# Will this change to a Trainium2 kernel pass its check?

The kernel runs 4 model parts in a row (deberta, vae, musicgen, opt350) on the 8 cores of one Trainium2 chip. It is written with Tile and Bass and kept as a source tree under src/, which a build step joins into one file. The check builds it, runs it in the instruction-level simulator with the race detector on, and compares the outputs with a reference. The source before the change passes.

## The change

~~~diff
--- a/src/deberta/attention.py
+++ b/src/deberta/attention.py
@@ -1,6 +1,7 @@
 from concourse import mybir
 from src.common.gemm import backwards
 from src.deberta.config import HEADS, TOKENS
+from src.deberta.qkv import keep_values, value_pairs
 ALU, ACT = mybir.AluOpType, mybir.ActivationFunctionType
 LOWEST = -3.0e38
 UNITS = 5 * HEADS
@@ -50,6 +51,8 @@
     def turn(self, u):
         if u < UNITS:
             self.pe.after(self.act, self.at["exp"][u])
+        if u == 0:
+            self.pe.after(self.act, max(self.at.pop(("v", 6)), self.at.pop(("v", 7))))
         if u > 0:
             self.pe.after(self.dve, max(self.at["keep_a"].get(u - 1, 0), self.at["send"].get(u - 4, 0)))
         if u < UNITS:
@@ -71,6 +74,14 @@
         self.pe.after(self.dve, self.at["out"][u])
         ps = self.arena.bank_bf(6)[p0:128, 512:640]
         self.at["turn_out"][u] = self.pe.up(self.nc.tensor.transpose(ps, self.d.mix[:, i, c0:c0 + 128 - p0], self.k.consts.eye[:]))
+    def values(self, i, bank):
+        ps = self.arena.bank(bank)[:, 0:384]
+        if ("v", bank) in self.at:
+            self.pe.after(self.act, self.at["v", bank])
+        for out, lhsT, rhs, start, stop in value_pairs(self.d, i, ps):
+            mm = self.nc.tensor.matmul(out, lhsT, rhs, start=start, stop=stop)
+        self.act.after(self.pe, self.pe.up(mm))
+        self.at["v", bank] = self.act.up(keep_values(self.nc.scalar.copy, self.d, i, ps))
     def keep_a(self, u):
         self.dve.after(self.pe, self.at["turn_out"].get(u - 3, self.at["turn_a"][u]))
         if u > 1:
@@ -113,6 +124,11 @@
         live = lambda back: 0 <= n - back < UNITS
         if live(-1):
             self.score(n + 1)
+        if n == 0:
+            self.values(4, 6)
+            self.values(6, 7)
+        if n == 1:
+            self.values(8, 6)
         if live(0):
             self.top(n)
             self.negate(n)
@@ -139,7 +155,8 @@
         s.dve.last(d.mixA, d.mix, d.b, *d.s, *d.pT, *d.win, d.small, psum)
         s.act.last(*d.s, *d.p, *d.pT, d.small, psum)
         s.pool.last(d.small)
-        s.pe.last(*d.qT, *d.kT, *d.p, *d.pT, d.v, d.mix, k.consts.eye, psum)
+        s.pe.last(*d.qT, *d.kT, *d.p, *d.pT, d.v, d.mix, d.xT, d.w_qkv[2], k.consts.eye, psum)
+        s.act.last(d.v)
     send_early()
     with k.sections.open("d_attend_end") as s:
         a.enter(s)
--- a/src/deberta/qkv.py
+++ b/src/deberta/qkv.py
@@ -4,6 +4,13 @@
 from src.deberta.config import DIM, KB, QUERIES, TOKENS
 ALU, ACT = mybir.AluOpType, mybir.ActivationFunctionType
 CHUNKS = ((0, 512), (512, 1024), (1024, 1280))
+def value_pairs(d, i, ps):
+    for j in range(2):
+        for a in range(KB):
+            lhsT = d.xT[:, a, 128 * (i + j):128 * (i + j) + 128]
+            yield ps[:, 192 * j:192 * j + 192], lhsT, d.w_qkv[2][:, a, :], a == 0, a == KB - 1
+def keep_values(copy, d, i, ps):
+    return copy(d.v[:, i:i + 2, :], ps.rearrange("p (n c) -> p n c", c=192))
 class Project:
     def __init__(self, k, d, s):
         self.k, self.d, self.s, self.nc = k, d, s, k.nc
@@ -52,14 +59,8 @@
             d.kT[half][0:rows, c0:c1], ps[0:rows], ACT.Identity, bias=d.b[0:rows, 3 * half + 1:3 * half + 2])
         self.group(c1 - c0, needs, pairs, keep, self.act)
     def values(self, i):
-        d, heads = self.d, lambda t: t.rearrange("p (n c) -> p n c", c=192)
-        def pairs(ps):
-            for j in range(2):
-                for a in range(KB):
-                    lhsT = d.xT[:, a, 128 * (i + j):128 * (i + j) + 128]
-                    yield heads(ps)[:, j, :], lhsT, d.w_qkv[2][:, a, :], a == 0, a == KB - 1
-        keep = lambda ps: self.nc.vector.tensor_copy(d.v[:, i:i + 2, :], heads(ps))
-        self.group(384, [self.kept[i], self.kept[i + 1]], pairs, keep, self.dve)
+        keep = lambda ps: keep_values(self.nc.vector.tensor_copy, self.d, i, ps)
+        self.group(384, [self.kept[i], self.kept[i + 1]], lambda ps: value_pairs(self.d, i, ps), keep, self.dve)
     def queries(self, half, c0, c1, needs):
         d, rows = self.d, 128 - 64 * half
         w = d.w_qkv[0][:, :, 128 * half:128 * half + rows]
@@ -88,9 +89,7 @@
         p.turn(6)
         p.keys(1, 0)
         p.turn(7)
-        p.values(4)
         p.turn(8)
-        p.values(6)
         p.turn(9)
         p.keys(0, 1)
         for steps, n in (p.kept[i] for i in (7, 9)):
@@ -98,7 +97,6 @@
         p.dve.after(p.dve)
         picked = p.pick()
         p.keys(1, 1)
-        p.values(8)
         p.keys(0, 2)
         p.keys(1, 2)
         for half in range(2):
--- a/src/opt350/layer.py
+++ b/src/opt350/layer.py
@@ -1,14 +1,15 @@
 from src.common.exchange import Exchange
 from src.opt350 import tail
-def load(k, o):
-    for n, t in (("k", o.k_past), ("v", o.v_past)):
-        source = k.ins[f"opt350_{n}_past"][:, :, :, :].rearrange("(g i) h (n l) e -> g n i h (l e)", g=2, l=2)
-        k.stream.load(t, *((t[64 * g:64 * g + 64], source[g]) for g in range(2)))
-    k.stream.load(o.w["o"], (o.w["o"][:], k.ins["opt350_w_o"][:, :]))
-    for n in ("q", "k", "v", "up"):
-        k.stream.rows(o.w[n], k.ins["opt350_w_" + n][:, :])
-def load_down(k, o):
-    k.stream.rows(o.w["down"], k.ins["opt350_w_down"][:, :])
+def load(k, o, *names):
+    for n in names:
+        if n in ("k_past", "v_past"):
+            t = getattr(o, n)
+            source = k.ins["opt350_" + n][:, :, :, :].rearrange("(g i) h (n l) e -> g n i h (l e)", g=2, l=2)
+            k.stream.load(t, *((t[64 * g:64 * g + 64], source[g]) for g in range(2)))
+        elif n == "o":
+            k.stream.load(o.w["o"], (o.w["o"][:], k.ins["opt350_w_o"][:, :]))
+        else:
+            k.stream.rows(o.w[n], k.ins["opt350_w_" + n][:, :])
 def run(k, o, prepare_ride, ride):
     flat = [part[:].rearrange("p a t -> p (a t)") for part in o.part]
     with Exchange(k, [o.got[0][:], o.got[1][:], ride[0]], 3) as x:
--- a/src/schedule.py
+++ b/src/schedule.py
@@ -42,10 +42,24 @@
     return Params(k, layer, vectors, PARAMS + 512 * slot, k.side)
 def between(k, m, o):
     musicgen.load(k, m, "down")
-    opt350.load(k, o)
+    opt350.load(k, o, "k_past")
     k.consts.cast()
     for p in (k.vp, k.mp, k.op):
         p.turn(7)
+def beside_vae(k, d, e, m, o):
+    def first():
+        ffn.turn_back(k, d)
+        k.stream.hold(e.norms[0].got[:])
+        opt350.load(k, o, "v_past")
+    def second():
+        embed.keys_of_memory(k, m)
+        k.stream.hold(e.norms[1].got[:])
+        opt350.load(k, o, "q", "k", "v", "o")
+    def third():
+        opt_attention.turn_keys(k, o)
+        k.stream.hold(e.norms[2].got[:])
+        opt350.load(k, o, "up")
+    return first, second, third, lambda: opt350.load(k, o, "down")
 def run(tc, ins, outs):
     with ExitStack() as stack:
         stack.enter_context(tc.manual_schedule())
@@ -73,10 +87,7 @@
         k.mp = params(k, "m", "musicgen_", MUSICGEN_VECTORS, 2)
         k.op = params(k, "o", "opt350_", OPT_VECTORS, 3)
         deberta.feed_forward(k, d, lambda: musicgen.load(k, m, "mem", "co", "up"), lambda: between(k, m, o))
-        vae.run(k, e, d.y0T, lambda: ffn.turn_back(k, d))
-        opt350.load_down(k, o)
-        embed.keys_of_memory(k, m)
-        opt_attention.turn_keys(k, o)
+        vae.run(k, e, d.y0T, beside_vae(k, d, e, m, o))
         only = dict(cond=nc.sync.partition_id() == 0)
         stores = [lambda: deberta.store_output(k, d, only), lambda: vae_attention.store_output(k, e, only)]
         musicgen.run(k, m, e.rows, o.xT, [vae_attention.home(e), deberta.home(d)], stores)
--- a/src/vae/attention.py
+++ b/src/vae/attention.py
@@ -29,7 +29,7 @@
 def keys(k, v):
     nc, g, psum = k.nc, v.norms[2], k.arena.psum
     with k.sections.open("v_keys") as s:
-        keep_warm(k, 6, 18)
+        keep_warm(k, 6, 4)
         done = groupnorm.combine(k, s, v, 2, k.vp.span("g_at", KB), k.vp.span("b_at", KB))
         keep_warm(k, 6, 8)
         ready = []
--- a/src/vae/conv.py
+++ b/src/vae/conv.py
@@ -28,7 +28,7 @@
     gain, bias = (k.vp.span(name + "_r" + str(n + 1), KB) for name in ("g", "b"))
     with k.sections.open(f"v_conv{n}") as s:
         pe, act, dve = s.pe, s.act, s.dve
-        keep_warm(k, 6, 18)
+        keep_warm(k, 6, 18 if n == 0 else 6)
         done = groupnorm.combine(k, s, v, n, gain, bias)
         edges.pick(k, s, v, g)
         act.after(dve, done)
--- a/src/vae/layer.py
+++ b/src/vae/layer.py
@@ -9,18 +9,20 @@
             k.stream.load(w, (w[:], k.ins["vae_w_" + n][:, :, :].rearrange("j (a p) c -> p j a c", p=128)))
         else:
             k.stream.rows(v.w[n], k.ins["vae_w_" + n][:, :])
-def run(k, v, y0T, beside_first):
+def run(k, v, y0T, beside):
     got = [g.got for g in v.norms]
     with Exchange(k, [got[0][:], got[1][:], got[2][:], v.got_k[:], v.got_v[:], v.rows[:]], 6) as x:
         conv.prepare(k, v)
         conv.first_stats(k, v, y0T)
         x.gather(0, got[0][:], v.norms[0].pay[:])
         tables.load(k, tables.SILU)
-        beside_first()
+        beside[0]()
         conv.first(k, v, y0T)
         x.gather(1, got[1][:], v.norms[1].pay[:])
+        beside[1]()
         conv.second(k, v, y0T)
         x.gather(2, got[2][:, :, 0:STATS], v.norms[2].pay[:, 0:STATS])
+        beside[2]()
         attention.keys(k, v)
         x.gather(3, v.got_k[:].rearrange("p r b t -> p r (b t)"), v.kT[:].rearrange("p b t -> p (b t)"), hold=True)
         attention.values(k, v)
@@ -28,4 +30,5 @@
         attention.queries(k, v)
         attention.attend(k, v)
         x.hand_over(5, v.rows[:], v.odd[:])
+        beside[3]()
 
~~~

## Review

The diff moves three value groups from the projection into the attention loop of src/deberta/attention.py on banks 6 and 7. The question for this file, opened because the first hunks lie in it: which instructions use banks 6 and 7, and which waits order them?

~~~text
$ cat -n src/deberta/attention.py | sed -n '1,80p'
1	from concourse import mybir
2	from src.common.gemm import backwards
3	from src.deberta.config import HEADS, TOKENS
4	ALU, ACT = mybir.AluOpType, mybir.ActivationFunctionType
5	LOWEST = -3.0e38
6	UNITS = 5 * HEADS
7	EARLY = 3
8	STEPS = ("score", "top", "neg", "exp", "turn_a", "turn_b", "keep_a", "keep_b", "mix", "out", "turn_out", "send")
9	class Attention:
10	    def __init__(self, k, d):
11	        self.k, self.d, self.nc, self.arena = k, d, k.nc, k.arena
12	        self.at = {name: {} for name in STEPS}
13	    def enter(self, s):
14	        self.pe, self.act, self.dve, self.pool = s.pe, s.act, s.dve, s.pool
15	        self.at = {name: dict.fromkeys(steps, 0) for name, steps in self.at.items()}
16	    def scores(self, u):
17	        return self.arena.bank(3 * (u % 2), 3)
18	    def score(self, u):
19	        h, i = divmod(u, 5)
20	        p0 = 64 * (h % 2)
21	        qT, kT = self.d.qT[h // 2][p0:p0 + 64, 128 * i:128 * i + 128], self.d.kT[h // 2][p0:p0 + 64, :]
22	        if u > 1:
23	            self.pe.after(self.dve, self.at["top"][u - 2])
24	        if u > 5:
25	            self.pe.after(self.dve, self.at["out"][u - 6])
26	        for c0, c1 in ((0, 512), (512, 1024), (1024, 1280)):
27	            mm = self.nc.tensor.matmul(self.scores(u)[:, c0:c1], qT, kT[:, c0:c1], start=True, stop=True)
28	        self.at["score"][u] = self.pe.up(mm)
29	    def top(self, u):
30	        d, (h, i) = self.d, divmod(u, 5)
31	        self.dve.after(self.pe, self.at["mix"][u - 4] if u > 3 else self.at["score"][u])
32	        if u > 1:
33	            self.dve.after(self.act, self.at["exp"][u - 2])
34	        win = d.win[h][:, 1024 - 256 * i:1024 - 256 * i + TOKENS]
35	        self.at["top"][u] = self.dve.up(self.nc.vector.tensor_tensor_reduce(
36	            d.s[u % 2][:], self.scores(u)[:, 0:TOKENS], win, 1.0, LOWEST, ALU.add, ALU.max, d.small[:, u, 0:1]))
37	    def negate(self, u):
38	        small = self.d.small
39	        self.pool.after(self.dve, self.at["top"][u])
40	        self.at["neg"][u] = self.pool.up(self.nc.gpsimd.tensor_scalar(small[:, u, 1:2], small[:, u, 0:1], -1.0, None, ALU.mult))
41	    def exp(self, u):
42	        d = self.d
43	        self.act.after(self.pool, self.at["neg"][u])
44	        if u > 1:
45	            self.act.after(self.pe, self.at["turn_b"][u - 2])
46	        self.at["exp"][u] = self.act.up(self.nc.scalar.activation(
47	            d.p[u % 2][:], d.s[u % 2][:], ACT.Exp, bias=d.small[:, u, 1:2], accum_out=d.small[:, u, 2:3]))
48	    def turned(self, bank, n):
49	        return self.arena.bank_bf(bank)[:, 0:128 * n].rearrange("p (a t) -> p a t", t=128)
50	    def turn(self, u):
51	        if u < UNITS:
52	            self.pe.after(self.act, self.at["exp"][u])
53	        if u > 0:
54	            self.pe.after(self.dve, max(self.at["keep_a"].get(u - 1, 0), self.at["send"].get(u - 4, 0)))
55	        if u < UNITS:
56	            self.turn_blocks(u, "turn_a", self.turned(6, EARLY), 0)
57	        if u >= 8:
58	            self.turn_out(u - 3)
59	        if u < UNITS:
60	            if u > 0:
61	                self.pe.after(self.act, self.at["keep_b"][u - 1])
62	            self.turn_blocks(u, "turn_b", self.turned(7, 10 - EARLY), EARLY)
63	    def turn_blocks(self, u, name, ps, first):
64	        for r in range(ps.shape[1]):
65	            block = self.d.p[u % 2][:, 128 * (first + r):128 * (first + r) + 128]
66	            mm = self.nc.tensor.transpose(ps[:, r, :], block, self.k.consts.eye[:])
67	        self.at[name][u] = self.pe.up(mm)
68	    def turn_out(self, u):
69	        h, i = divmod(u, 5)
70	        c0, p0 = (0, 0) if h == 1 else (128, 64)
71	        self.pe.after(self.dve, self.at["out"][u])
72	        ps = self.arena.bank_bf(6)[p0:128, 512:640]
73	        self.at["turn_out"][u] = self.pe.up(self.nc.tensor.transpose(ps, self.d.mix[:, i, c0:c0 + 128 - p0], self.k.consts.eye[:]))
74	    def keep_a(self, u):
75	        self.dve.after(self.pe, self.at["turn_out"].get(u - 3, self.at["turn_a"][u]))
76	        if u > 1:
77	            self.dve.after(self.pe, self.at["mix"][u - 2])
78	        self.at["keep_a"][u] = self.dve.up(self.nc.vector.tensor_copy(self.d.pT[u % 2][:, 0:EARLY, :], self.turned(6, EARLY)))
79	    def keep_b(self, u):
80	        self.act.after(self.pe, self.at["turn_b"][u])
~~~

Lines 54 to 62 show pe waiting for keep_a and keep_b before it reuses banks 6 and 7, and line 15 rebuilds every entry of at with dict.fromkeys, which would fail on the plain counts stored under ("v", bank). The rest of the file should show: at which n do turn(0) and mix(0) come, and where does the second section enter?

~~~text
$ cat -n src/deberta/attention.py | sed -n '80,158p'
80	        self.act.after(self.pe, self.at["turn_b"][u])
81	        if u > 1:
82	            self.act.after(self.pe, self.at["mix"][u - 2])
83	        self.at["keep_b"][u] = self.act.up(self.nc.scalar.copy(self.d.pT[u % 2][:, EARLY:10, :], self.turned(7, 10 - EARLY)))
84	    def mix(self, u):
85	        d, h = self.d, u // 5
86	        self.pe.after(self.dve, self.at["keep_a"][u])
87	        self.pe.after(self.act, self.at["keep_b"][u])
88	        if u > 3:
89	            self.pe.after(self.dve, self.at["out"][u - 4])
90	        for r in range(10):
91	            mm = self.nc.tensor.matmul(self.mixed(u), d.pT[u % 2][:, r, :], d.v[:, r, 64 * h:64 * h + 64], start=r == 0, stop=r == 9)
92	        self.at["mix"][u] = self.pe.up(mm)
93	    def mixed(self, u):
94	        return self.scores(u)[:, TOKENS:TOKENS + 64]
95	    def out(self, u):
96	        d, (h, i) = self.d, divmod(u, 5)
97	        inv = d.small[:, u, 3:4]
98	        self.dve.after(self.act, self.at["exp"][u])
99	        self.dve.up(self.nc.vector.reciprocal(inv, d.small[:, u, 2:3]))
100	        self.dve.after(self.pe, self.at["mix"][u])
101	        self.dve.after(self.dve)
102	        self.at["out"][u] = self.dve.up(self.nc.vector.tensor_scalar(d.mix[:, i, 64 * h:64 * h + 64], self.mixed(u), inv, None, ALU.mult))
103	    def send(self, u):
104	        h, i = divmod(u, 5)
105	        rows = slice(0, 128) if h == 1 else slice(64, 128)
106	        ps = backwards(self.arena.bank_bf(6)[rows, 512:640])
107	        to = (self.d.mixA if h == 1 else self.d.mixB)[rows]
108	        to, q = (to[:, :, 0:16], 16) if i == 0 else (to[:, 2 * i - 2:2 * i, 16:80], 64)
109	        self.dve.after(self.pe, self.at["turn_out"][u])
110	        bias = self.d.b[rows, 2:3] if h == 1 else self.d.b[rows, 5:6]
111	        self.at["send"][u] = self.dve.up(self.nc.vector.tensor_scalar(to, ps.rearrange("p (s q) -> p s q", q=q), bias, None, ALU.add))
112	    def tick(self, n):
113	        live = lambda back: 0 <= n - back < UNITS
114	        if live(-1):
115	            self.score(n + 1)
116	        if live(0):
117	            self.top(n)
118	            self.negate(n)
119	        if live(1):
120	            self.exp(n - 1)
121	        if n >= 2:
122	            self.turn(n - 2)
123	        if live(4):
124	            self.out(n - 4)
125	        if live(2):
126	            self.keep_a(n - 2)
127	            self.keep_b(n - 2)
128	        if live(5) and n >= 10:
129	            self.send(n - 5)
130	        if live(3):
131	            self.mix(n - 3)
132	def attend(k, d, send_early):
133	    a, psum = Attention(k, d), k.arena.psum
134	    with k.sections.open("d_attend") as s:
135	        a.enter(s)
136	        a.score(0)
137	        for n in range(UNITS):
138	            a.tick(n)
139	        s.dve.last(d.mixA, d.mix, d.b, *d.s, *d.pT, *d.win, d.small, psum)
140	        s.act.last(*d.s, *d.p, *d.pT, d.small, psum)
141	        s.pool.last(d.small)
142	        s.pe.last(*d.qT, *d.kT, *d.p, *d.pT, d.v, d.mix, k.consts.eye, psum)
143	    send_early()
144	    with k.sections.open("d_attend_end") as s:
145	        a.enter(s)
146	        for n in range(UNITS, UNITS + 5):
147	            a.tick(n)
148	        s.dve.last(d.mixB, d.mix, d.b, *d.pT, d.small, psum)
149	        s.act.last(d.s[0], d.p[0], *d.pT, d.small, psum)
150	        s.pe.last(*d.p, *d.pT, d.v, d.mix, k.consts.eye, psum)
~~~

Lines 113 to 131 put turn(0) at n equal to 2 and mix(0) at n equal to 3, after the values that the diff adds at n 0 and 1; the diff's turn(0) pops both ("v", bank) counts before line 145 rebuilds at. From the diff's loads, xT and w_qkv[2]: which src lines define the stream, hold and last, place the maps, and name these tiles?

~~~text
$ grep -rnE 'class (Stream|Sections?|Arena|Map|Exchange|Lane|Engine|Queue)|def (hold|last|rows|load|gather|hand_over|keep_warm|open|after|turn_keys|turn_back|keys_of_memory|plan|place)\b|w_qkv|\bd\.xT|\.map import|k_past|v_past' src
src/opt350/tail.py:34:        s.pe.last(*(o.w[n] for n in "qkvo"), o.xT, o.q_diag, o.kT, o.qk, o.ones, o.p16, o.new, o.v_past, o.pT, o.mix, k.consts.eye, k.consts.all32, k.arena.psum)
src/opt350/layer.py:3:def load(k, o):
src/opt350/layer.py:4:    for n, t in (("k", o.k_past), ("v", o.v_past)):
src/opt350/plan.py:2:from src.common.map import OPT_DOWN, OPT_TURNED, OPT_WEIGHTS, OPT_WORK
src/opt350/plan.py:11:        self.k_past = at("o_k_past", [128, B // 2, 2, 128], BF, o + 24_576)
src/opt350/plan.py:12:        self.v_past = at("o_v_past", [128, B // 2, 2, 128], BF, o + 30_720)
src/opt350/attention.py:6:def turn_keys(k, o):
src/opt350/attention.py:16:                        block = o.k_past[:, 4 * j + i, h, 64 * l:64 * l + 64]
src/opt350/attention.py:21:        s.pe.last(o.k_past, k.consts.eye, k.arena.psum)
src/opt350/attention.py:74:                    v = o.v_past[rows, i, h, 64 * l:64 * l + 64]
src/deberta/plan.py:2:from src.common.map import DEBERTA_DOWN, DEBERTA_TOKENS, DEBERTA_UP, VAE_WORK
src/deberta/plan.py:15:        self.w_qkv = [at(f"d_w_{n}", [128, KB, 192], BF, o + 2_304 * i) for i, n in enumerate("qkv")]
src/deberta/ffn.py:77:def turn_back(k, d):
src/deberta/load.py:8:        k.stream.rows(d.w_qkv[i], k.ins["deberta_w_" + name][:, :])
src/deberta/qkv.py:20:        out = d.xT[:, :, 128 * i:128 * i + 128]
src/deberta/qkv.py:49:        w = d.w_qkv[1][:, :, 128 * half:128 * half + rows]
src/deberta/qkv.py:50:        pairs = lambda ps: [(ps[0:rows], w[:, a, :], d.xT[:, a, c0:c1], a == 0, a == KB - 1) for a in range(KB)]
src/deberta/qkv.py:59:                    lhsT = d.xT[:, a, 128 * (i + j):128 * (i + j) + 128]
src/deberta/qkv.py:60:                    yield heads(ps)[:, j, :], lhsT, d.w_qkv[2][:, a, :], a == 0, a == KB - 1
src/deberta/qkv.py:65:        w = d.w_qkv[0][:, :, 128 * half:128 * half + rows]
src/deberta/qkv.py:72:        d, part = self.d, [self.d.xT[:].ap[0][0], 128]
src/deberta/qkv.py:73:        view = d.xT[:, :, bass.ds(self.k.parity_v * 128, TOKENS - 128)]
src/deberta/qkv.py:107:        s.pe.last(*d.x, d.xT, d.xqT, *d.w_qkv, k.arena.psum, k.consts.eye)
src/deberta/qkv.py:109:        s.act.last(d.xT, *d.kT, k.arena.psum, d.b)
src/deberta/qkv.py:110:        s.dve.last(d.xT, d.xqT, d.v, *d.qT, d.b, k.arena.psum)
src/deberta/qkv.py:112:    part = [d.xT[:].ap[0][0], 128]
src/deberta/qkv.py:115:        view = d.xT[:, :, bass.ds(start, span)]
src/musicgen/layer.py:3:def load(k, m, *names):
src/musicgen/plan.py:2:from src.common.map import MUSICGEN_DOWN, MUSICGEN_WEIGHTS, MUSICGEN_WORK
src/musicgen/embed.py:3:def keys_of_memory(k, m):
src/vae/edges.py:17:def load(k, v):
src/vae/layer.py:5:def load(k, v, *names):
src/vae/plan.py:2:from src.common.map import EDGES, HOME_1, VAE_WEIGHTS, VAE_WORK
src/schedule.py:5:from src.common.map import PARAMS
src/common/warm.py:1:def keep_warm(k, bank, n):
src/common/section.py:9:    def after(self, other, n=None):
src/common/section.py:12:    def last(self, *tensors):
src/common/section.py:15:class Sections:
src/common/section.py:20:    def open(self, name, dma=()):
src/common/section.py:27:class Section:
(52 lines in all)
~~~

The last grep listed src/common/map.py as imported by four plans, and src/common/section.py for last; it showed no definition of the stream or hold in src. The plans place v_past at o plus 30720. From those lines: at which byte ranges do the opt350 and vae tiles lie, and what are the region bases?

~~~text
$ grep -rnE 'at\(f?"[ov]_|^[A-Z_0-9, ]*(OPT_|VAE_|EDGES|DEBERTA_|HOME_|MUSICGEN_)[A-Z_0-9, ]*=|(OPT|VAE)_(WORK|WEIGHTS|DOWN|TURNED)$|\b[o-z], ?.*= ?(OPT|VAE)_|\b[owh] = (OPT|VAE|HOME|EDGES)' src
src/opt350/plan.py:2:from src.common.map import OPT_DOWN, OPT_TURNED, OPT_WEIGHTS, OPT_WORK
src/opt350/plan.py:6:        at, o = arena.place, OPT_WEIGHTS
src/opt350/plan.py:7:        self.w = {n: at(f"o_w_{n}", [128, KB, 128], BF, o + 2_048 * i) for i, n in enumerate("qkv")}
src/opt350/plan.py:8:        self.w["o"] = at("o_w_o", [128, DIM], BF, o + 6_144)
src/opt350/plan.py:9:        self.w["up"] = at("o_w_up", [128, KB, HID], BF, o + 8_192)
src/opt350/plan.py:10:        self.w["down"] = at("o_w_down", [128, HB, DIM], BF, OPT_DOWN)
src/opt350/plan.py:11:        self.k_past = at("o_k_past", [128, B // 2, 2, 128], BF, o + 24_576)
src/opt350/plan.py:12:        self.v_past = at("o_v_past", [128, B // 2, 2, 128], BF, o + 30_720)
src/opt350/plan.py:13:        self.kT = at("o_kT", [128, B // 2, 2, 128], BF, OPT_TURNED)
src/opt350/plan.py:14:        o = OPT_WORK
src/opt350/plan.py:15:        self.xT = at("o_xT", [128, KB, B], BF, o)
src/opt350/plan.py:16:        self.q = at("o_q", [128, B], F32, o + 384)
src/opt350/plan.py:17:        self.k = at("o_k", [128, B], F32, o + 480)
src/opt350/plan.py:18:        self.v = at("o_v", [128, B], F32, o + 576)
src/opt350/plan.py:19:        self.q_two = at("o_q_two", [128, B, 2], F32, o + 672)
src/opt350/plan.py:20:        self.qk = at("o_qk", [128, B, 2], F32, o + 864)
src/opt350/plan.py:21:        self.q_diag = at("o_q_diag", [128, B, 2 * B], BF, o + 1_056)
src/opt350/plan.py:23:        self.p = at("o_p", [2 * B, PAST + 1], F32, o)
src/opt350/plan.py:24:        self.p16 = at("o_p16", [2 * B, PAST], BF, o + 544)
src/opt350/plan.py:25:        self.pT = at("o_pT", [128, 2, 2 * B], BF, o + 1_216 + 6_912)
src/opt350/plan.py:26:        self.new = at("o_new", [2 * B, B], F32, o + 896)
src/opt350/plan.py:27:        self.small = at("o_small", [128, 4], F32, o + 992)
src/opt350/plan.py:28:        self.ones = at("o_ones", [128, 1], F32, o + 1_024)
src/opt350/plan.py:29:        self.vnew = at("o_vnew", [128, B], F32, o + 1_056)
src/opt350/plan.py:30:        self.mix = at("o_mix", [128, B], BF, o + 1_152)
src/opt350/plan.py:31:        self.part = [at(f"o_part{i}", [128, KB, B], BF, o + 1_216 + 384 * i) for i in range(2)]
src/opt350/plan.py:32:        self.got = [at(f"o_got{i}", [128, 8, KB * B], BF, o + 1_984 + 3_072 * i) for i in range(2)]
src/opt350/plan.py:34:        self.z = at("o_z", [128, KB, B], F32, o)
src/opt350/plan.py:35:        self.work = at("o_work", [128, KB, B], F32, o + 768)
src/opt350/plan.py:36:        self.x1 = at("o_x1", [128, KB, B], F32, o + 1_536)
src/opt350/plan.py:37:        self.sq = at("o_sq", [128, KB, B], BF, o + 2_304)
src/opt350/plan.py:38:        self.zb = at("o_zb", [128, KB, B], BF, OPT_WORK + 2_400)
src/opt350/plan.py:39:        self.x1b = at("o_x1b", [128, KB, B], BF, o + 2_688)
src/opt350/plan.py:40:        self.stat = at("o_stat", [128, B], F32, o + 3_072)
src/opt350/plan.py:41:        self.hid = at("o_hid", [128, HB, B], BF, o + 3_168)
src/opt350/plan.py:42:        self.y = at("o_y", [B, DIM], BF, OPT_WORK)
src/deberta/plan.py:2:from src.common.map import DEBERTA_DOWN, DEBERTA_TOKENS, DEBERTA_UP, VAE_WORK
src/vae/plan.py:2:from src.common.map import EDGES, HOME_1, VAE_WEIGHTS, VAE_WORK
src/vae/plan.py:6:        self.pay = at(f"v_pay{n}", [128, PAY], F32, o)
src/vae/plan.py:7:        self.got = at(f"v_got{n}", [128, 8, PAY], F32, o + 128)
(88 lines in all)
~~~

Those lines placed the opt350 tiles by offset but did not show the region bases or most of the vae tiles, since 88 lines matched. The plans import their bases from src/common, which also holds section.py and warm.py. The question for src/common: what values have the region bases, how does last act on its tensors when called twice, and what does keep_warm write?

~~~text
$ grep -rnE '^[A-Z_0-9, ]{4,} = |^# |^ +[0-9_, ]+\)?$|tensors|lasts?\b|keep_warm|bank|def __exit__|def after|wait|hold|dma|release' src/common
src/common/params.py:22:    def turn(self, bank):
src/common/params.py:24:        ps = k.arena.bank_bf(bank)[:, 0:self.rows]
src/common/norm.py:2:ALU, ACT = mybir.AluOpType, mybir.ActivationFunctionType
src/common/norm.py:3:def normalize(k, s, z, zb, c, sq, stat, banks, eps, ready, parts, idle=None):
src/common/norm.py:6:    mean, var = (k.arena.bank(b)[:, 0:n] for b in banks)
src/common/warm.py:1:def keep_warm(k, bank, n):
src/common/warm.py:2:    out = k.arena.bank(bank)[:, 0:384].rearrange("p (a t) -> p a t", t=128)
src/common/section.py:1:ENGINES = ("tensor", "scalar", "vector", "gpsimd", "sync")
src/common/section.py:9:    def after(self, other, n=None):
src/common/section.py:11:            self.engine.wait_ge(other.sem, other.n if n is None else n)
src/common/section.py:12:    def last(self, *tensors):
src/common/section.py:14:        self.done.setdefault((self.sem, self.n), []).extend(t if hasattr(t, "space") and hasattr(t, "ap") and not hasattr(t, "alloc_name") else t[:] for t in tensors)
src/common/section.py:19:        self.dma = {}
src/common/section.py:20:    def open(self, name, dma=()):
src/common/section.py:23:        for d in dma:
src/common/section.py:24:            if d not in self.dma:
src/common/section.py:25:                self.dma[d] = self.tc.alloc_semaphore(f"dma_{d}")
src/common/section.py:26:        return Section(self, name, sems, {d: self.dma[d] for d in dma})
src/common/section.py:28:    def __init__(self, owner, name, sems, dma):
src/common/section.py:33:        self.dma = {d: Steps(nc.sync, sem, self.done) for d, sem in dma.items()}
src/common/section.py:37:    def __exit__(self, *error):
src/common/arena.py:2:BF, F32 = mybir.dt.bfloat16, mybir.dt.float32
src/common/arena.py:3:SIZE = 212_800
src/common/arena.py:4:BANK = 512
src/common/arena.py:18:    def bank(self, i, n=1):
src/common/arena.py:20:    def bank_bf(self, i, n=1):
src/common/arena.py:21:        return self.bank(i, n).bitcast(BF)
src/common/gemm.py:3:    last = len(pairs) - 1
src/common/gemm.py:5:        mm = nc.tensor.matmul(out, lhsT, rhs, start=i == 0, stop=i == last)
src/common/stream.py:10:                self.engine.dma_start(out=out, in_=in_).then_inc(sem, 16)
src/common/stream.py:11:    def hold(self, tensor):
src/common/tables.py:1:LN_EXP, GELU, SILU = "natural_log_exp_and_others", "gelu_apprx_tanh_and_others", "silu_and_others"
src/common/roots.py:3:MAGIC = float(0x5F1FFFF9)
src/common/roots.py:4:STEPS = ((-0.703952253, 0.703952253 * 2.38924456), (-0.5, 1.5))
src/common/rows.py:2:ALU, ACT = mybir.AluOpType, mybir.ActivationFunctionType
src/common/rows.py:27:def turn(k, s, xn, hT, gain, bias, ready, banks, same=False):
src/common/rows.py:31:        ps = k.arena.bank_bf(banks[half])[:, 0:4 * t].rearrange("p (a t) -> p a t", t=t)
src/common/rows.py:38:            ps = k.arena.bank_bf(banks[half])[:, 0:4 * t].rearrange("p (a t) -> p a t", t=t)[:, a, :]
src/common/consts.py:3:MASKED = -1.0e30
src/common/exchange.py:2:from concourse.libnrt import PhysicalAddress, get_dma_mask_from_physical, logical_to_physical_core_id
(75 lines in all)
~~~

In section.py line 14, last extends the list for the pair of semaphore and count, so a second call adds tensors; warm.py lines 1 and 2 show keep_warm on the first 384 columns of a bank. The limit hid the region constants, and stream.py line 11 defines hold. For the vae tiles and the bases of OPT_WEIGHTS: which numbers place them against one another?

~~~text
$ grep -rnE 'at\(f?"v_|^[A-Z_0-9, ]*(VAE|OPT|EDGES|HOME|PARAMS|DEBERTA|MUSICGEN)[A-Z_0-9, ]* = |VAE_WORK,?|VAE_WEIGHTS|= HOME_1|Norm\(' src
src/deberta/plan.py:2:from src.common.map import DEBERTA_DOWN, DEBERTA_TOKENS, DEBERTA_UP, VAE_WORK
src/deberta/plan.py:54:        self.home = at("d_home", [HALF, 8, 2, KB * 128], BF, VAE_WORK)
src/vae/plan.py:2:from src.common.map import EDGES, HOME_1, VAE_WEIGHTS, VAE_WORK
src/vae/plan.py:6:        self.pay = at(f"v_pay{n}", [128, PAY], F32, o)
src/vae/plan.py:7:        self.got = at(f"v_got{n}", [128, 8, PAY], F32, o + 128)
src/vae/plan.py:8:        self.sums = at(f"v_sums{n}", [128, 2 * KB], F32, o + 896)
src/vae/plan.py:9:        self.mean = at(f"v_mean{n}", [128, 2, KB], F32, o + 928)
src/vae/plan.py:10:        self.t = at(f"v_t{n}", [128, 3, KB], F32, o + 960)
src/vae/plan.py:11:        self.a = at(f"v_a{n}", [128, KB], F32, o + 1_024)
src/vae/plan.py:12:        self.b = at(f"v_b{n}", [128, KB], F32, o + 1_056)
src/vae/plan.py:15:        at, o = arena.place, VAE_WEIGHTS
src/vae/plan.py:16:        self.w_c = [at(f"v_w_c{i}", [128, 3, KB, DIM], BF, o + 12_288 * i) for i in range(2)]
src/vae/plan.py:18:        self.w = {n: at(f"v_w_{n}", [128, KB, DIM], BF, o + 4_096 * i) for i, n in enumerate("qkvo")}
src/vae/plan.py:19:        o = VAE_WORK
src/vae/plan.py:20:        self.got_k = at("v_got_k", [128, 8, KB, MINE], BF, o)
src/vae/plan.py:21:        self.got_v = at("v_got_v", [128, 8, DIM], BF, o + 8_192)
src/vae/plan.py:23:        self.norms = [Norm(at, n, o + 1_088 * n) for n in range(3)]
src/vae/plan.py:25:        self.h = at("v_h", [128, KB, 2, RUN + 2], BF, o)
src/vae/plan.py:26:        self.y = at("v_y", [128, KB, MINE], F32, o + 1_056)
src/vae/plan.py:27:        self.x1 = at("v_x1", [128, KB, MINE], F32, o + 3_104)
src/vae/plan.py:29:        self.edge = at("v_edge", [128, 4, 32], F32, EDGES)
src/vae/plan.py:30:        self.picked = at("v_picked", [128, KB, 4, 32], F32, o)
src/vae/plan.py:31:        self.ends = at("v_ends", [128, KB, 4], F32, o + 2_048)
src/vae/plan.py:32:        self.valid = at("v_valid", [128, 4], F32, o + 2_112)
src/vae/plan.py:33:        self.b_time = at("v_b_time", [128, KB], F32, o + 2_144)
src/vae/plan.py:34:        self.top = at("v_top", [128, 4], F32, o + 2_176)
src/vae/plan.py:35:        self.q = at("v_q", [128, KB, MINE], BF, o)
src/vae/plan.py:36:        self.h3 = at("v_h3", [128, KB, MINE], BF, o + 1_024)
src/vae/plan.py:38:        self.kT = at("v_kT", [128, KB, MINE], BF, o)
src/vae/plan.py:39:        self.v = at("v_v", [128, DIM], BF, o + 1_024)
src/vae/plan.py:40:        self.junk = at("v_junk", [128, 2, KB, MINE], BF, o + 2_048)
src/vae/plan.py:41:        self.p = at("v_p", [128, 8 * MINE], BF, o + 2_048)
src/vae/plan.py:42:        self.pT = at("v_pT", [128, 8, MINE], BF, o + 4_096)
src/vae/plan.py:43:        self.mix = at("v_mix", [128, KB, MINE], BF, o + 6_144)
src/vae/plan.py:44:        self.y1T = at("v_y1T", [128, KB, MINE], BF, o + 7_168)
src/vae/plan.py:45:        self.y1 = at("v_y1", [128, DIM], BF, o + 2_048)
src/vae/plan.py:46:        self.odd = at("v_odd", [64, DIM], BF, o + 3_072)
src/vae/plan.py:47:        self.rows = at("v_rows", [128, DIM], BF, o + 8_192)
src/vae/plan.py:48:        self.home = at("v_home", [MINE, 8, DIM], BF, HOME_1)
src/common/map.py:1:PARAMS = 5_376
(55 lines in all)
~~~

The tiles of vae/plan.py are now listed: each got at norm offset plus 128, got_k and got_v from VAE_WORK, w_c and the four w tiles from VAE_WEIGHTS; only PARAMS at 5376 came out of map.py. From src/common: what are the remaining bases, and what does the stream put on its engine in load, rows and hold?

~~~text
$ grep -rnE '^(VAE|OPT|EDGES|HOME|MUSICGEN|DEBERTA)[A-Z_0-9, ]*=|self\.engine|hold|\btensor\b[^.]|then_inc|critical|alloc_sem|self\.done|def (load|rows)' src/common
src/common/section.py:1:ENGINES = ("tensor", "scalar", "vector", "gpsimd", "sync")
src/common/section.py:4:        self.engine, self.sem, self.done, self.n = engine, sem, done, 0
src/common/section.py:6:        inst.then_inc(self.sem, by)
src/common/section.py:11:            self.engine.wait_ge(other.sem, other.n if n is None else n)
src/common/section.py:14:        self.done.setdefault((self.sem, self.n), []).extend(t if hasattr(t, "space") and hasattr(t, "ap") and not hasattr(t, "alloc_name") else t[:] for t in tensors)
src/common/section.py:18:        self.sets = [{e: tc.alloc_semaphore(f"step_{e}_{i}") for e in ENGINES[:4]} for i in range(sets)]
src/common/section.py:25:                self.dma[d] = self.tc.alloc_semaphore(f"dma_{d}")
src/common/section.py:29:        self.done = {}
src/common/section.py:30:        self.guard = owner.tc.tile_critical(name=name, done=self.done)
src/common/section.py:32:        self.pe, self.act, self.dve, self.pool = (Steps(getattr(nc, e), sems[e], self.done) for e in ENGINES[:4])
src/common/section.py:33:        self.dma = {d: Steps(nc.sync, sem, self.done) for d, sem in dma.items()}
src/common/gemm.py:12:    return bass.AP(ap.tensor, ap.offset + step * (n - 1), [[part, p], *runs, [-step, n]])
src/common/stream.py:3:        self.tc, self.engine, self.name, self.turn = tc, engine, name, 0
src/common/stream.py:4:        self.ring = [tc.alloc_semaphore(f"{name}_{i}") for i in range(depth)]
src/common/stream.py:5:    def load(self, tensor, *pieces):
src/common/stream.py:8:        with self.tc.tile_critical(name=f"{self.name}_{self.turn}", done={(sem, 16 * len(pieces)): [tensor[:]]}):
src/common/stream.py:10:                self.engine.dma_start(out=out, in_=in_).then_inc(sem, 16)
src/common/stream.py:11:    def hold(self, tensor):
src/common/stream.py:12:        self.engine.keepalive_nop([self.engine.lower_ap(tensor)])
src/common/stream.py:13:    def rows(self, tensor, source):
src/common/stream.py:14:        self.load(tensor, (tensor[:], source.rearrange("(a p) c -> p a c", p=128)))
src/common/tables.py:2:def load(k, name):
src/common/consts.py:35:    def load_eye(self, stream):
src/common/consts.py:40:    def load_rest(self, stream):
src/common/exchange.py:17:    def wait(self, i, inc, out, hold=False):
src/common/exchange.py:18:        self.cc.wait_inc(self.cc.sems[i], inc, acquire=[out], block_collective=hold)
src/common/exchange.py:19:    def gather(self, i, out, in_, pattern=BY_SENDER, hold=False):
src/common/exchange.py:20:        self.wait(i, self.send(i, out, in_, repeat=pattern), out, hold)
src/common/map.py:2:EDGES = 7_424
src/common/map.py:3:VAE_WEIGHTS = 7_936
src/common/map.py:4:MUSICGEN_WORK = VAE_WEIGHTS
src/common/map.py:5:OPT_WORK = 33_408
src/common/map.py:6:DEBERTA_UP = VAE_WEIGHTS + 40_960
src/common/map.py:7:OPT_WEIGHTS = DEBERTA_UP
src/common/map.py:8:MUSICGEN_DOWN = OPT_WEIGHTS + 16_384
src/common/map.py:9:DEBERTA_DOWN = DEBERTA_UP + 36_864
src/common/map.py:10:VAE_WORK = DEBERTA_DOWN
src/common/map.py:11:DEBERTA_TOKENS = DEBERTA_DOWN + 36_864
src/common/map.py:12:OPT_DOWN = DEBERTA_TOKENS
src/common/map.py:13:OPT_TURNED = DEBERTA_TOKENS + 8_192
(43 lines in all)
~~~

The bases are VAE_WEIGHTS 7936, OPT_WEIGHTS 48896, VAE_WORK 85760, OPT_DOWN 122624 (equal to DEBERTA_TOKENS) and OPT_TURNED 130816; hold adds a keepalive nop on the stream's engine. For xT and w_qkv[2], now read in d_attend, and y0T, used by the vae: do s, p, pT, win, mix or o_kT share their bytes in src/deberta/plan.py?

~~~text
$ cat -n src/deberta/plan.py | sed -n '1,60p'
1	from src.common.arena import BF, F32
2	from src.common.map import DEBERTA_DOWN, DEBERTA_TOKENS, DEBERTA_UP, VAE_WORK
3	from src.deberta.config import HALF, HB, KB, MINE, QUERIES, TOKENS, WINDOW
4	class Plan:
5	    def __init__(self, arena):
6	        at = arena.place
7	        self.w_up = [at(f"d_w_up{i}", [128, KB, 768], BF, DEBERTA_UP + 9_216 * i) for i in range(4)]
8	        self.w_down = [at(f"d_w_down{i}", [128, 6, KB * 128], BF, DEBERTA_DOWN + 9_216 * i) for i in range(4)]
9	        o = DEBERTA_TOKENS
10	        self.xT = at("d_xT", [128, KB, TOKENS], BF, o)
11	        self.x = [at(f"d_x{i}", [128, 2, KB * 128], BF, o + 15_360 + 3_072 * i) for i in range(5)]
12	        self.s = [at(f"d_s{i}", [128, TOKENS], F32, o + 15_360 + 5_120 * i) for i in range(2)]
13	        self.p = [at(f"d_p{i}", [128, TOKENS], BF, o + 25_600 + 2_560 * i) for i in range(2)]
14	        o += 30_720
15	        self.w_qkv = [at(f"d_w_{n}", [128, KB, 192], BF, o + 2_304 * i) for i, n in enumerate("qkv")]
16	        o += 6_912
17	        self.kT = [at(f"d_kT{i}", [128, TOKENS], BF, o + 2_560 * i) for i in range(2)]
18	        o += 5_120
19	        self.qT = [at(f"d_qT{i}", [128, QUERIES], BF, o + 1_280 * i) for i in range(2)]
20	        self.v = at("d_v", [128, TOKENS // 128, 192], BF, o + 2_560)
21	        self.mix = at("d_mix", [128, 5, 192], BF, o + 6_400)
22	        o += 8_320
23	        self.win = [at(f"d_win{h}", [128, WINDOW], BF, o + 4_608 * h) for h in range(3)]
24	        o += 13_824
25	        self.pT = [at(f"d_pT{i}", [128, 10, 128], BF, o + 2_560 * i) for i in range(2)]
26	        self.xqT = at("d_xqT", [128, KB, QUERIES], BF, o)
27	        o += 7_680
28	        self.mixA = at("d_mixA", [128, 8, HALF], BF, o)
29	        self.mixB = at("d_mixB", [128, 8, HALF], BF, o + 1_280)
30	        self.gotA = at("d_gotA", [128, 8, HALF], BF, o + 2_560)
31	        self.gotB = at("d_gotB", [128, 8, HALF], BF, o + 3_840)
32	        o += 5_120
33	        self.small = at("d_small", [128, 15, 4], F32, o)
34	        self.b_rows = at("d_b_rows", [3, 192], BF, o + 256)
35	        self.b = at("d_b", [128, 6], F32, o + 640)
36	        o += 672
37	        self.w_oA = at("d_w_oA", [128, 4, KB * 128], BF, o)
38	        self.w_oB = at("d_w_oB", [128, 2, KB * 128], BF, o + 6_144)
39	        o += 9_216
40	        self.xoT = at("d_xoT", [128, KB, MINE], BF, o)
41	        self.end = o + 1_920
42	        o = DEBERTA_TOKENS
43	        self.z = at("d_z", [128, KB, MINE], F32, o)
44	        self.work = at("d_work", [128, KB, MINE], F32, o + 3_840)
45	        self.x1 = at("d_x1", [128, KB, MINE], F32, o + 7_680)
46	        self.x1b = at("d_x1b", [128, KB, MINE], BF, o + 13_440)
47	        o += 15_360
48	        self.sq = at("d_sq", [128, KB, MINE], BF, o + 10_240)
49	        self.zb = at("d_zb", [128, KB, MINE], BF, o + 12_160)
50	        self.hid = at("d_hid", [128, HB, MINE], BF, o)
51	        self.stat = at("d_stat", [128, MINE], F32, o + 7_680)
52	        self.y0T = at("d_y0T", [128, KB, MINE], BF, o + 8_320)
53	        self.y0 = at("d_y0", [HALF, 2, KB * 128], BF, o)
54	        self.home = at("d_home", [HALF, 8, 2, KB * 128], BF, VAE_WORK)
~~~

In deberta/plan.py, xT takes offsets 0 to 15360 and w_qkv[2] 35328 to 37632 from DEBERTA_TOKENS; s, p, kT, qT, v, mix, win, pT and y0T lie outside both, and y0T (offset 23680) lies outside o_kT. The diff now runs turn_keys before the vae's key projection: does turn_keys touch, besides kT, any OPT_WORK tile (base 33408), which lies among the vae's weights?

~~~text
$ cat -n src/opt350/attention.py | sed -n '1,34p'
1	import concourse.bass as bass
2	from concourse import mybir
3	from src.common.gemm import accumulate
4	from src.opt350.config import B, KB, PAST, SCALE
5	ALU, ACT = mybir.AluOpType, mybir.ActivationFunctionType
6	def turn_keys(k, o):
7	    nc = k.nc
8	    with k.sections.open("o_keys") as s:
9	        s.pool.up(nc.gpsimd.memset(o.q_diag[:], 0.0))
10	        s.pool.up(nc.gpsimd.memset(o.ones[:], 1.0))
11	        for j in range(3):
12	            ps = k.arena.bank_bf(3 + j).rearrange("p (i l t) -> p i l t", i=4, l=2)
13	            for i in range(4):
14	                for l in range(2):
15	                    for h in range(2):
16	                        block = o.k_past[:, 4 * j + i, h, 64 * l:64 * l + 64]
17	                        mm = nc.tensor.transpose(ps[64 * h:64 * h + 64, i, l, :], block, k.consts.eye[:])
18	            s.act.after(s.pe, s.pe.up(mm))
19	            s.act.up(nc.scalar.copy(o.kT[:, 4 * j:4 * j + 4], ps))
20	        s.pool.last(o.q_diag, o.ones)
21	        s.pe.last(o.k_past, k.consts.eye, k.arena.psum)
22	        s.act.last(o.kT, k.arena.psum)
23	def project(k, s, o):
24	    nc, dve = k.nc, s.dve
25	    for i, n in enumerate("qkv"):
26	        s.pe.up(accumulate(nc, k.arena.bank(1 + i)[:, 0:B], [(o.w[n][:, a, :], o.xT[:, a, :]) for a in range(KB)]))
27	    for i, (n, out) in enumerate((("q", o.q), ("k", o.k), ("v", o.v))):
28	        dve.after(s.pe, s.pe.n - 2 + i)
29	        dve.up(nc.vector.tensor_scalar(out[:], k.arena.bank(1 + i)[:, 0:B], k.op.col("b_" + n), None, ALU.add))
30	    two = lambda t: t[:].unsqueeze(2).to_broadcast([128, B, 2])
31	    head = k.consts.head32.unsqueeze(1).to_broadcast([128, B, 2])
32	    flat = o.q_diag[:].rearrange("p b c -> p (b c)")
33	    diagonal = bass.AP(flat.tensor, flat.offset, [flat.ap[0], [2 * B + 2, B], [1, 2]])
34	    dve.after(dve)
~~~

Lines 9 and 10 answer yes: turn_keys also clears q_diag (OPT_WORK plus 1056, hence 34464 to 36768, with 48 columns per row if B is 24) and sets ones. For the vae tiles w of plan.py line 18, found by the earlier grep: which offset stands before them, and which later sections read or release w q and w k?

~~~text
$ grep -rnE 'o \+= |o = |\.w\[|\.last\(|sections\.open|w_c\b|KB.* = |load\(k, v' src/vae
src/vae/config.py:2:KB = DIM // 128
src/vae/edges.py:17:def load(k, v):
src/vae/layer.py:5:def load(k, v, *names):
src/vae/layer.py:8:            w = v.w_c[n == "c2"]
src/vae/layer.py:11:            k.stream.rows(v.w[n], k.ins["vae_w_" + n][:, :])
src/vae/plan.py:15:        at, o = arena.place, VAE_WEIGHTS
src/vae/plan.py:16:        self.w_c = [at(f"v_w_c{i}", [128, 3, KB, DIM], BF, o + 12_288 * i) for i in range(2)]
src/vae/plan.py:17:        o += 24_576
src/vae/plan.py:19:        o = VAE_WORK
src/vae/plan.py:22:        o += 16_384
src/vae/plan.py:24:        o += 3_264
src/vae/plan.py:28:        o += 5_152
src/vae/plan.py:37:        o += 2_208
src/vae/conv.py:14:    with k.sections.open("v_stats") as s:
src/vae/conv.py:20:            e.last(y0T, g.pay, v.junk)
src/vae/conv.py:21:        s.pool.last(y0T, g.pay)
src/vae/conv.py:29:    with k.sections.open(f"v_conv{n}") as s:
src/vae/conv.py:43:            return nc.tensor.matmul(ps, v.w_c[n][:, j, a, 128 * m:128 * m + 128], v.h[:, a, :, j:j + RUN], start=start, stop=stop)
src/vae/conv.py:58:        s.pe.last(v.w_c[n], v.h, g.sums, k.consts.all32, k.consts.eye, k.arena.psum)
src/vae/conv.py:59:        s.pool.last(g.got, v.edge, v.picked)
src/vae/conv.py:60:        s.act.last(v.h, v.ends, g.a, g.b)
src/vae/conv.py:72:        s.pool.last(v.y, g.pay)
src/vae/conv.py:73:        s.act.last(y0T, v.y, v.b_time, g.pay, k.arena.psum)
src/vae/conv.py:74:        s.dve.last(v.y, v.junk, g.pay)
src/vae/conv.py:85:        s.act.last(v.y, v.x1, v.junk, g.pay)
src/vae/conv.py:86:        s.dve.last(y0T, v.x1, g.pay)
src/vae/attention.py:31:    with k.sections.open("v_keys") as s:
src/vae/attention.py:45:        at = spread_out(k, s, v.w["k"], v.h3, ready, range(KB))
src/vae/attention.py:47:        s.pe.last(v.w["k"], v.h3, g.sums, k.consts.all32, k.consts.eye, psum)
src/vae/attention.py:48:        s.act.last(v.x1, v.h3, g.a, g.b, v.kT, k.vp.cols, psum)
src/vae/attention.py:52:    with k.sections.open("v_values") as s:
src/vae/attention.py:54:            mm = nc.tensor.matmul(k.arena.bank(4), v.h3[:, a, :], v.w["v"][:, a, :], start=a == 0, stop=a == KB - 1)
src/vae/attention.py:58:        s.pe.last(v.h3, v.w["v"], k.arena.psum)
src/vae/attention.py:59:        s.act.last(v.v, k.arena.psum)
src/vae/attention.py:61:    with k.sections.open("v_queries") as s:
src/vae/attention.py:62:        at = spread_out(k, s, v.w["q"], v.h3, None, range(KB))
src/vae/attention.py:65:        s.pe.last(v.h3, v.w["q"], k.consts.eye, k.arena.psum)
src/vae/attention.py:67:            e.last(v.q, k.vp.cols, k.arena.psum)
src/vae/attention.py:70:    with k.sections.open("v_attend") as s:
src/vae/attention.py:105:        at = spread_out(k, s, v.w["o"], v.mix, ready, range(4, 8))
(45 lines in all)
~~~

Plan.py lines 15 to 18 put v_w_q at 7936 plus 24576, so 32512 to 36608 at 4096 bytes each, and attention.py lines 61 to 65 read and release it only in v_queries; q_diag begins inside it. From arena.py, where place is defined according to the plans: how does the arena give an address to a tile that overlaps another?

~~~text
$ cat -n src/common/arena.py | sed -n '1,40p'
1	from concourse import mybir
2	BF, F32 = mybir.dt.bfloat16, mybir.dt.float32
3	SIZE = 212_800
4	BANK = 512
5	class Arena:
6	    def __init__(self, tc, stack):
7	        self.nc = tc.nc
8	        self.base = -(-self.nc.sbuf_base // 64) * 64
9	        slack = self.base - self.nc.sbuf_base
10	        stack.enter_context(self.nc.sbuf_tensor("arena", [128, SIZE + slack], mybir.dt.uint8))
11	        self.psum = stack.enter_context(self.nc.psum_tensor("psum", [128, 8 * BANK], F32))
12	    def place(self, name, shape, dtype, offset):
13	        width = mybir.dt.size(dtype) if hasattr(mybir.dt, "size") else {BF: 2, F32: 4}[dtype]
14	        for n in shape[1:]:
15	            width *= n
16	        assert offset % 32 == 0 and 0 <= offset and offset + width <= SIZE, (name, offset, width)
17	        return self.nc.alloc_sbuf_tensor_at(name, shape, dtype, offset=self.base + offset)
18	    def bank(self, i, n=1):
19	        return self.psum[:, i * BANK:(i + n) * BANK]
20	    def bank_bf(self, i, n=1):
21	        return self.bank(i, n).bitcast(BF)
~~~

Lines 12 to 17 of arena.py check alignment and that the tile lies within the arena, then call alloc_sbuf_tensor_at, so place gives out fixed addresses without an overlap check. From that call: do the libraries track which tensor holds a byte, and what do they report when an overwritten tensor is read?

~~~text
$ grep -rnE 'alloc_sbuf_tensor_at|[Uu]ninit|unwritten|[Ss]tale|clobber|overwritten by|another tensor|other tensor|belongs to|last_writer|owner_of|no longer' lib/concourse
(library or docs, not printed)
~~~

The grep matched 88 lines of lib/concourse, 40 printed; timeline_sim.py line 176 shows a default-on check of uninitialized reads, but the lines did not show whether bytes are tracked by tensor. The name of the failure therefore rests on the overlap read in plan.py and attention.py. The question left for the run: is v_w_q read after q_diag has taken its bytes, and how is it reported?

## Verdict

1. The change moves deberta values into attention, splits the opt350 loads, and runs turn_keys (src/opt350/attention.py 6-22) after vae conv.second, before v_keys. It formerly ran after vae.run.
2. Banks 6 and 7: values run at n 0 and 1, turn(0) at n 2. Pe waits for the act copies, mix(0) on pe waits for keep_b(0), which follows those copies on act, and both extra counts are popped before the second enter. Closed in deberta/attention.py.
3. xT and w_qkv[2], read later: deberta/plan.py places s, p, kT, qT, v, mix, win and pT outside both. Closed for those tiles.
4. k_past and v_past lie at 73472 to 85760, between the vae weights and VAE_WORK; y0T lies outside o_kT. Closed.
5. The greatest risk: turn_keys line 9 clears q_diag at OPT_WORK 33408 + 1056 = 34464. v_w_q starts at 7936 + 24576 = 32512 and spans 4096 bytes, to 36608. v_queries (vae/attention.py 61-65) reads it after v_keys and v_values. Previously the vae had finished with its weights before the memset; now the memset comes first in program order. arena.place checks no overlap, and no reload of w_q was seen. The read then finds bytes that are q_diag's. It fires, likely as a bad read; without tracking by tensor the same zeros would give wrong values.
6. Still open: tiles of keys_of_memory, stream ring reuse, hold, the load time of w_q, and the removed projection groups.

Forecast: bad read.

## The check

~~~text
tile_stack_deberta_vae_musicgen_opt350.py: 41 modules, 1858 lines
E   concourse.bass_interp.WorkerFailure: Worker process crashed during simulation: 3 (exit code 1), 5 (exit code 1), 7 (exit code 1), 8 (exit code 1)
E   Worker 3 raised RuntimeError: Attempt to read data for sbuf tensor timed_kernel/v_w_k_158 (id: 69) accessed memory that's potentially conflicting with
E     - timed_kernel/o_q_diag_258 (debug: Some(OpDebugInfo(OpDebugInfoData { op_name: None, tensorizer_id: None, filename: Some("tile_stack_deberta_vae_musicgen_opt350.py"), lineno: Some(62), bass_funcname: Some("common_arena__Arena.place"), kernel_name: Some("test_tile_stack_deberta_vae_musicgen_opt350:timed_kernel"), 
E    [len(self.mem_ids) = 198]
E   caused by RuntimeError: in instruction I-2692: OpDebugInfo(OpDebugInfoData { op_name: None, tensorizer_id: None, filename: Some("tile_stack_deberta_vae_musicgen_opt350.py"), lineno: Some(1472), bass_funcname: Some("vae_attention__spread_out"), kernel_name: Some("test_tile_stack_deberta_vae_musicgen_opt350:timed_kernel"), 
E   (The other workers' errors are in this exception's `raised`, and on stderr.)
1 failed
~~~

## Finding the cause

The run names v_w_k, read in spread_out, as conflicting with o_q_diag, so the cause is the clear at attention.py line 9 reaching past v_w_q into v_w_k. The verdict left keys_of_memory open; it now runs before the second convolution. In src/musicgen: where do its tiles lie?

~~~text
$ grep -rnE 'at\(f?"m_|o = |o \+= ' src/musicgen/plan.py
6:        at, o = arena.place, MUSICGEN_WEIGHTS
7:        self.w = {n: at(f"m_w_{n}", [128, KB, 128], BF, o + 2_048 * i) for i, n in enumerate(("q", "k", "v", "cq"))}
8:        o += 8_192
9:        self.w |= {n: at(f"m_w_{n}", [128, MB, 128], BF, o + 1_536 * i) for i, n in enumerate(("ck", "cv"))}
10:        o += 3_072
11:        self.w |= {n: at(f"m_w_{n}", [128, KB, DIM], BF, o + 16_384 * i) for i, n in enumerate(("o", "co"))}
12:        o += 32_768
13:        self.w["up"] = at("m_w_up", [128, KB, HID], BF, o)
14:        self.mem = at("m_mem", [128, MEM], BF, o + 8_192)
15:        self.memT = at("m_memT", [128, MB, T], BF, o + 9_728)
16:        self.ckT = at("m_ckT", [128, T], BF, o + 11_264)
17:        self.cv = at("m_cv", [128, 128], BF, o + 11_520)
18:        self.w["down"] = at("m_w_down", [128, HB, DIM], BF, MUSICGEN_DOWN)
19:        o = MUSICGEN_WORK
20:        self.x = at("m_x", [T, DIM], F32, o)
21:        self.xn = at("m_xn", [T, DIM], BF, o + 4_096)
22:        self.hT = at("m_hT", [128, KB, T], BF, o + 6_144)
23:        o += 8_192
24:        self.qT = at("m_qT", [128, T], BF, o)
25:        self.kT = at("m_kT", [128, T], BF, o + 256)
26:        self.v = at("m_v", [128, 128], BF, o + 512)
27:        self.s = at("m_s", [T, 2, T], F32, o + 768)
28:        self.p = at("m_p", [T, 2, T], BF, o + 1_792)
29:        self.pT = at("m_pT", [T, 2, T], BF, o + 2_304)
30:        self.mix = [at(f"m_mix{i}", [128, T], BF, o + 2_816 + 256 * i) for i in range(2)]
31:        self.got = [at(f"m_got{i}", [128, 8, T], BF, o + 3_328 + 2_048 * i) for i in range(2)]
32:        self.small = at("m_small", [128, 24], F32, o + 7_424)
33:        self.soft = at("m_soft", [128, 4, 2], F32, o + 7_520)
34:        o += 7_552
35:        self.hid = at("m_hid", [128, HB, T], BF, o)
36:        self.part = at("m_part", [T, DIM], BF, o + 1_024)
37:        self.tail = at("m_tail", [128, KB, TAIL], BF, o + 3_072)
38:        self.got_tail = at("m_got_tail", [128, 8, KB * TAIL], BF, o + 3_456)
39:        self.xT_tail = at("m_xT_tail", [128, KB, TAIL], F32, o + 6_528)
40:        o += 7_296
41:        self.got_rows = at("m_got_rows", [128, DIM], BF, o)
42:        self.y2_mine = at("m_y2_mine", [16, DIM], BF, MUSICGEN_WORK + 6_144)
43:        self.y2 = at("m_y2", [128, DIM], BF, MUSICGEN_WORK + 4_096)
~~~

The earlier grep pointed to src/musicgen/embed.py line 3 for keys_of_memory. The question for these lines: which tiles, PSUM banks and engines does keys_of_memory use, and does it clear anything for later as turn_keys does?

~~~text
$ cat -n src/musicgen/embed.py | sed -n '1,40p'
1	from src.common.gemm import accumulate
2	from src.musicgen.config import MB, T
3	def keys_of_memory(k, m):
4	    nc = k.nc
5	    with k.sections.open("m_memory") as s:
6	        ps = k.arena.bank_bf(1)[:, 0:MB * T].rearrange("p (a t) -> p a t", t=T)
7	        for a in range(MB):
8	            mm = nc.tensor.transpose(ps[:, a, :], m.mem[:, 128 * a:128 * a + 128], k.consts.eye[:])
9	        s.dve.after(s.pe, s.pe.up(mm))
10	        s.pe.after(s.dve, s.dve.up(nc.vector.tensor_copy(m.memT[:], ps)))
11	        out = k.arena.bank(2)
12	        accumulate(nc, out[:, 0:T], [(m.w["ck"][:, a, :], m.memT[:, a, :]) for a in range(MB)])
13	        s.dve.after(s.pe, s.pe.up(accumulate(nc, out[:, 128:256], [(m.memT[:, a, :], m.w["cv"][:, a, :]) for a in range(MB)])))
14	        s.dve.up(nc.vector.tensor_copy(m.ckT[:], out[:, 0:T]))
15	        s.dve.up(nc.vector.tensor_copy(m.cv[:], out[:, 128:256]))
16	        s.pe.last(m.mem, m.memT, m.w["ck"], m.w["cv"], k.consts.eye, k.arena.psum)
17	        s.dve.last(m.memT, m.ckT, m.cv, k.arena.psum)
~~~

keys_of_memory writes memT, ckT and cv on dve and banks 1 and 2; these SBUF tiles follow MUSICGEN_WEIGHTS, whose value is not printed yet, and clear nothing in MUSICGEN_WORK. One possible cure is to move the clear of q_diag past the vae. From attention.py after line 22, where project was seen to use q_diag: where are q_diag and ones next written and read, and on which engines?

~~~text
$ cat -n src/opt350/attention.py | sed -n '23,95p'
23	def project(k, s, o):
24	    nc, dve = k.nc, s.dve
25	    for i, n in enumerate("qkv"):
26	        s.pe.up(accumulate(nc, k.arena.bank(1 + i)[:, 0:B], [(o.w[n][:, a, :], o.xT[:, a, :]) for a in range(KB)]))
27	    for i, (n, out) in enumerate((("q", o.q), ("k", o.k), ("v", o.v))):
28	        dve.after(s.pe, s.pe.n - 2 + i)
29	        dve.up(nc.vector.tensor_scalar(out[:], k.arena.bank(1 + i)[:, 0:B], k.op.col("b_" + n), None, ALU.add))
30	    two = lambda t: t[:].unsqueeze(2).to_broadcast([128, B, 2])
31	    head = k.consts.head32.unsqueeze(1).to_broadcast([128, B, 2])
32	    flat = o.q_diag[:].rearrange("p b c -> p (b c)")
33	    diagonal = bass.AP(flat.tensor, flat.offset, [flat.ap[0], [2 * B + 2, B], [1, 2]])
34	    dve.after(dve)
35	    s.pe.after(dve, dve.up(nc.vector.tensor_tensor(diagonal, two(o.q), head, ALU.mult)))
36	    dve.up(nc.vector.tensor_tensor(o.q_two[:], two(o.q), head, ALU.mult))
37	    dve.after(dve)
38	    return dve.up(nc.vector.tensor_tensor(o.qk[:], o.q_two[:], two(o.k), ALU.mult))
39	def attend(k, s, o, multiplied):
40	    nc, bank = k.nc, k.arena.bank
41	    pe, act, dve = s.pe, s.act, s.dve
42	    scores = bank(4)[0:2 * B, 0:PAST + 1]
43	    keys = lambda b: o.kT[:, b % 12, :, 64 * (b // 12):64 * (b // 12) + 64]
44	    out = scores[:, 0:PAST].rearrange("p (l n) -> p l n", l=2)
45	    accumulate(nc, out, [(o.q_diag[:, b, :], keys(b)) for b in range(B)])
46	    pe.after(dve, multiplied)
47	    mm = nc.tensor.matmul(scores[:, PAST:PAST + 1], o.qk[:].rearrange("p b h -> p (b h)"), o.ones[:], start=True, stop=True)
48	    dve.after(pe, pe.up(mm))
49	    top, neg, total, inv = (o.small[0:2 * B, j:j + 1] for j in range(4))
50	    dve.up(nc.vector.tensor_reduce(top, scores, mybir.AxisListType.X, ALU.max))
51	    dve.after(dve)
52	    act.after(dve, dve.up(nc.vector.tensor_scalar(neg, top, -SCALE, None, ALU.mult)))
53	    dve.after(act, act.up(nc.scalar.activation(o.p[:], scores, ACT.Exp, bias=neg, scale=SCALE, accum_out=total)))
54	    dve.up(nc.vector.reciprocal(inv, total))
55	    dve.after(dve)
56	    pe.after(dve, dve.up(nc.vector.tensor_scalar(o.p16[:], o.p[:, 0:PAST], inv, None, ALU.mult)))
57	    ps = k.arena.bank_bf(5)[:, 0:4 * B].rearrange("p (l c) -> p l c", l=2)
58	    for l in range(2):
59	        for g in range(2):
60	            mm = nc.tensor.transpose(ps[64 * g:64 * g + 64, l, :], o.p16[:, 64 * l:64 * l + 64], k.consts.eye[0:2 * B, 0:2 * B])
61	    act.after(pe, pe.up(mm))
62	    kept = act.up(nc.scalar.copy(o.pT[:], ps))
63	    pe.after(dve, dve.up(nc.vector.tensor_scalar(o.new[:], k.consts.same32[0:2 * B, :], o.p[:, PAST:PAST + 1], inv, ALU.mult, ALU.mult)))
64	    new = bank(6)[:, 0:B]
65	    dve.after(pe, pe.up(nc.tensor.matmul(new, k.consts.spread32[0:2 * B, :], o.new[:], start=True, stop=True)))
66	    dve.up(nc.vector.tensor_tensor(o.vnew[:], o.v[:], new, ALU.mult))
67	    pe.after(act, kept)
68	    for i in range(12):
69	        for g in range(2):
70	            b, rows = 12 * g + i, slice(64 * g, 64 * g + 64)
71	            for h in range(2):
72	                out = mixed(k, g)[64 * h:64 * h + 64, i:i + 1]
73	                for l in range(2):
74	                    v = o.v_past[rows, i, h, 64 * l:64 * l + 64]
75	                    mm = nc.tensor.matmul(out, v, o.pT[rows, l, 2 * b + h:2 * b + h + 1], start=l == 0, stop=l == 1)
76	    dve.after(pe, pe.up(mm))
77	    dve.after(dve)
78	    for g in range(2):
79	        cols = slice(12 * g, 12 * g + 12)
80	        dve.up(nc.vector.tensor_tensor(o.mix[:, cols], mixed(k, g), o.vnew[:, cols], ALU.add))
81	def mixed(k, g):
82	    return k.arena.bank(7 if g else 5)[:, 0:12]
~~~

The musicgen plan printed the tiles of lines 6 to 17 as offsets from MUSICGEN_WEIGHTS, and the moved keys_of_memory writes there. The question for the whole of src: what is MUSICGEN_WEIGHTS, where are turn_keys, q_diag and ones named, and at which offset from OPT_WORK does the plan place ones?

~~~text
$ grep -rnE 'MUSICGEN_WEIGHTS|HOME_1|HOME_0|turn_keys|q_diag|o\.ones|opt_attention|from src.opt350|project\(|o \+= [0-9_]+$|self\.ones' src
src/opt350/tail.py:4:from src.opt350 import attention
src/opt350/tail.py:5:from src.opt350.config import B, EPS, HB, KB
src/opt350/tail.py:31:        attention.attend(k, s, o, attention.project(k, s, o))
src/opt350/tail.py:34:        s.pe.last(*(o.w[n] for n in "qkvo"), o.xT, o.q_diag, o.kT, o.qk, o.ones, o.p16, o.new, o.v_past, o.pT, o.mix, k.consts.eye, k.consts.all32, k.arena.psum)
src/opt350/tail.py:36:        s.dve.last(o.q, o.k, o.v, o.q_two, o.qk, o.q_diag, o.small, o.p, o.p16, o.new, o.vnew, o.mix, o.xT, o.part[0], k.op.cols, k.consts.all32, k.arena.psum)
src/opt350/layer.py:2:from src.opt350 import tail
src/opt350/plan.py:3:from src.opt350.config import B, DIM, HB, HID, KB, PAST
src/opt350/plan.py:21:        self.q_diag = at("o_q_diag", [128, B, 2 * B], BF, o + 1_056)
src/opt350/plan.py:22:        o += 3_360
src/opt350/plan.py:28:        self.ones = at("o_ones", [128, 1], F32, o + 1_024)
src/opt350/plan.py:33:        o += 8_320
src/opt350/attention.py:4:from src.opt350.config import B, KB, PAST, SCALE
src/opt350/attention.py:6:def turn_keys(k, o):
src/opt350/attention.py:9:        s.pool.up(nc.gpsimd.memset(o.q_diag[:], 0.0))
src/opt350/attention.py:10:        s.pool.up(nc.gpsimd.memset(o.ones[:], 1.0))
src/opt350/attention.py:20:        s.pool.last(o.q_diag, o.ones)
src/opt350/attention.py:23:def project(k, s, o):
src/opt350/attention.py:32:    flat = o.q_diag[:].rearrange("p b c -> p (b c)")
src/opt350/attention.py:45:    accumulate(nc, out, [(o.q_diag[:, b, :], keys(b)) for b in range(B)])
src/opt350/attention.py:47:    mm = nc.tensor.matmul(scores[:, PAST:PAST + 1], o.qk[:].rearrange("p b h -> p (b h)"), o.ones[:], start=True, stop=True)
src/main.py:4:from src.opt350.config import SPEC as OPT_SPEC
src/deberta/layer.py:4:    qkv.project(k, d)
src/deberta/plan.py:14:        o += 30_720
src/deberta/plan.py:16:        o += 6_912
src/deberta/plan.py:18:        o += 5_120
src/deberta/plan.py:22:        o += 8_320
src/deberta/plan.py:24:        o += 13_824
src/deberta/plan.py:27:        o += 7_680
src/deberta/plan.py:32:        o += 5_120
src/deberta/plan.py:36:        o += 672
src/deberta/plan.py:39:        o += 9_216
src/deberta/plan.py:47:        o += 15_360
src/deberta/qkv.py:78:def project(k, d):
src/musicgen/plan.py:2:from src.common.map import MUSICGEN_DOWN, MUSICGEN_WEIGHTS, MUSICGEN_WORK
src/musicgen/plan.py:6:        at, o = arena.place, MUSICGEN_WEIGHTS
src/musicgen/plan.py:8:        o += 8_192
src/musicgen/plan.py:10:        o += 3_072
src/musicgen/plan.py:12:        o += 32_768
src/musicgen/plan.py:23:        o += 8_192
src/musicgen/plan.py:34:        o += 7_552
(60 lines in all)
~~~

The diff's beside_vae in src/schedule.py calls turn_keys in third, and the fourth function runs after the vae's last section. The question for this file, now holding the change: in which order do the four functions follow, and what does each call?

~~~text
$ cat -n src/schedule.py | sed -n '1,80p'
1	from contextlib import ExitStack
2	from src.common import tables
3	from src.common.arena import Arena
4	from src.common.consts import Consts
5	from src.common.map import PARAMS
6	from src.common.params import Params
7	from src.common.section import Sections
8	from src.common.stream import Stream
9	from src.deberta import ffn
10	from src.deberta import layer as deberta
11	from src.deberta import load as deberta_load
12	from src.deberta.config import VECTORS as DEBERTA_VECTORS
13	from src.deberta.plan import Plan as DebertaPlan
14	from src.musicgen import embed, mlp
15	from src.musicgen import layer as musicgen
16	from src.musicgen.config import VECTORS as MUSICGEN_VECTORS
17	from src.musicgen.plan import Plan as MusicgenPlan
18	from src.opt350 import attention as opt_attention
19	from src.opt350 import layer as opt350
20	from src.opt350.config import VECTORS as OPT_VECTORS
21	from src.opt350.plan import Plan as OptPlan
22	from src.vae import attention as vae_attention
23	from src.vae import edges
24	from src.vae import layer as vae
25	from src.vae.config import VECTORS as VAE_VECTORS
26	from src.vae.plan import Plan as VaePlan
27	class Kernel:
28	    def __init__(self, tc, ins, outs, stack):
29	        self.tc, self.nc, self.ins, self.outs = tc, tc.nc, ins, outs
30	        self.arena = Arena(tc, stack)
31	        self.consts = Consts(self.nc, self.arena, 0)
32	        self.sections = Sections(tc, self.nc)
33	        self.stream = Stream(tc, self.nc.sync, "stream", 8)
34	        self.start = Stream(tc, self.nc.scalar, "start", 2)
35	        self.side = Stream(tc, self.nc.gpsimd, "side", 4)
36	    def read_index(self):
37	        self.parity_v = self.nc.vector.partition_id() % 2
38	        self.rank_g = self.nc.gpsimd.partition_id()
39	        self.parity_g = self.rank_g % 2
40	def params(k, layer, prefix, names, slot):
41	    vectors = [(n, k.ins[prefix + n] if n != "time" else k.ins[prefix + n][0, :]) for n in names]
42	    return Params(k, layer, vectors, PARAMS + 512 * slot, k.side)
43	def between(k, m, o):
44	    musicgen.load(k, m, "down")
45	    opt350.load(k, o, "k_past")
46	    k.consts.cast()
47	    for p in (k.vp, k.mp, k.op):
48	        p.turn(7)
49	def beside_vae(k, d, e, m, o):
50	    def first():
51	        ffn.turn_back(k, d)
52	        k.stream.hold(e.norms[0].got[:])
53	        opt350.load(k, o, "v_past")
54	    def second():
55	        embed.keys_of_memory(k, m)
56	        k.stream.hold(e.norms[1].got[:])
57	        opt350.load(k, o, "q", "k", "v", "o")
58	    def third():
59	        opt_attention.turn_keys(k, o)
60	        k.stream.hold(e.norms[2].got[:])
61	        opt350.load(k, o, "up")
62	    return first, second, third, lambda: opt350.load(k, o, "down")
63	def run(tc, ins, outs):
64	    with ExitStack() as stack:
65	        stack.enter_context(tc.manual_schedule())
66	        k = Kernel(tc, ins, outs, stack)
67	        nc = k.nc
68	        d, e, m, o = DebertaPlan(k.arena), VaePlan(k.arena), MusicgenPlan(k.arena), OptPlan(k.arena)
69	        k.read_index()
70	        k.consts.load_eye(k.start)
71	        deberta_load.first(k, d)
72	        tables.load(k, tables.LN_EXP)
73	        nc.gpsimd.keepalive_nop([nc.gpsimd.lower_ap(d.x[3][:])])
74	        deberta_load.second(k, d)
75	        k.stream.hold(d.win[2][:])
76	        deberta_load.third(k, d)
77	        k.dp = params(k, "d", "deberta_", DEBERTA_VECTORS, 0)
78	        vae.load(k, e, "c1", "c2")
79	        deberta.project_and_mix(k, d)
80	        k.stream.hold(d.gotB[64:128])
~~~

q_diag and ones lie in OPT_WORK (ones at 33408 plus 3360 plus 1024), and tail.py line 31 is the reader's caller; schedule.py lines 58 to 62 call turn_keys in third. MUSICGEN_WEIGHTS fell past the limit. The question for map.py lines 14 on: where does it start?

~~~text
$ grep -rnE 'MUSICGEN|HOME|TURNED|ROWS' src/common/map.py
4:MUSICGEN_WORK = VAE_WEIGHTS
8:MUSICGEN_DOWN = OPT_WEIGHTS + 16_384
13:OPT_TURNED = DEBERTA_TOKENS + 8_192
14:HOME_1 = DEBERTA_TOKENS + 18_432
16:MUSICGEN_WEIGHTS = DEBERTA_HEADS
~~~

The run's message printed Worker 3 alone in full and said that the other workers' errors stand elsewhere. The question for check.log: do workers 5, 7 and 8 name v_w_k too, or another tensor, such as got of the third norm that the diff's hold reads?

~~~text
$ grep -rnE 'Attempt to read data|uninitialized|^ *- timed_kernel|Race|deadlock' check.log
34:RuntimeError: Attempt to read data for sbuf tensor timed_kernel/v_w_k_158 (id: 69) accessed memory that's potentially conflicting with
54:RuntimeError: Attempt to read data for sbuf tensor timed_kernel/v_w_k_158 (id: 69) accessed memory that's potentially conflicting with
74:RuntimeError: Attempt to read data for sbuf tensor timed_kernel/v_w_k_158 (id: 69) accessed memory that's potentially conflicting with
94:RuntimeError: Attempt to read data for sbuf tensor timed_kernel/v_w_k_158 (id: 69) accessed memory that's potentially conflicting with
111:E   Worker 3 raised RuntimeError: Attempt to read data for sbuf tensor timed_kernel/v_w_k_158 (id: 69) accessed memory that's potentially conflicting with
~~~

schedule.py was printed as far as line 80, where the hold on gotB stands. The question for its remaining lines: what follows vae.run in program order?

~~~text
$ cat -n src/schedule.py | sed -n '78,110p'
78	        vae.load(k, e, "c1", "c2")
79	        deberta.project_and_mix(k, d)
80	        k.stream.hold(d.gotB[64:128])
81	        vae.load(k, e, *"kvqo")
82	        musicgen.load(k, m, "ck", "cv", "q", "k", "v", "o", "cq")
83	        k.dp.turn(7)
84	        edges.load(k, e)
85	        k.consts.load_rest(k.side)
86	        k.vp = params(k, "v", "vae_", VAE_VECTORS, 1)
87	        k.mp = params(k, "m", "musicgen_", MUSICGEN_VECTORS, 2)
88	        k.op = params(k, "o", "opt350_", OPT_VECTORS, 3)
89	        deberta.feed_forward(k, d, lambda: musicgen.load(k, m, "mem", "co", "up"), lambda: between(k, m, o))
90	        vae.run(k, e, d.y0T, beside_vae(k, d, e, m, o))
91	        only = dict(cond=nc.sync.partition_id() == 0)
92	        stores = [lambda: deberta.store_output(k, d, only), lambda: vae_attention.store_output(k, e, only)]
93	        musicgen.run(k, m, e.rows, o.xT, [vae_attention.home(e), deberta.home(d)], stores)
94	        ride = m.y2[:], m.y2_mine[:], "R p c -> S (R p) c"
95	        opt350.run(k, o, lambda: mlp.fold_rows(k, m), ride)
96	        musicgen.store_output(k, m)
~~~

All the error lines that the grep printed from the log name v_w_k, and the listing does not show the other tensor; schedule.py lines 90 to 95 show vae.run, then musicgen.run, then opt350.run, which is the reader's side. A separate clear could have its own section. From section.py, found earlier to define Sections: how are the semaphore sets chosen on opening, and may a section use pool alone?

~~~text
$ cat -n src/common/section.py | sed -n '1,45p'
1	ENGINES = ("tensor", "scalar", "vector", "gpsimd", "sync")
2	class Steps:
3	    def __init__(self, engine, sem, done):
4	        self.engine, self.sem, self.done, self.n = engine, sem, done, 0
5	    def up(self, inst, by=1):
6	        inst.then_inc(self.sem, by)
7	        self.n += by
8	        return self.n
9	    def after(self, other, n=None):
10	        if n != 0:
11	            self.engine.wait_ge(other.sem, other.n if n is None else n)
12	    def last(self, *tensors):
13	        assert self.n, "nothing counted yet"
14	        self.done.setdefault((self.sem, self.n), []).extend(t if hasattr(t, "space") and hasattr(t, "ap") and not hasattr(t, "alloc_name") else t[:] for t in tensors)
15	class Sections:
16	    def __init__(self, tc, nc, sets=2):
17	        self.tc, self.nc, self.turn = tc, nc, 0
18	        self.sets = [{e: tc.alloc_semaphore(f"step_{e}_{i}") for e in ENGINES[:4]} for i in range(sets)]
19	        self.dma = {}
20	    def open(self, name, dma=()):
21	        sems = self.sets[self.turn % len(self.sets)]
22	        self.turn += 1
23	        for d in dma:
24	            if d not in self.dma:
25	                self.dma[d] = self.tc.alloc_semaphore(f"dma_{d}")
26	        return Section(self, name, sems, {d: self.dma[d] for d in dma})
27	class Section:
28	    def __init__(self, owner, name, sems, dma):
29	        self.done = {}
30	        self.guard = owner.tc.tile_critical(name=name, done=self.done)
31	        nc = owner.nc
32	        self.pe, self.act, self.dve, self.pool = (Steps(getattr(nc, e), sems[e], self.done) for e in ENGINES[:4])
33	        self.dma = {d: Steps(nc.sync, sem, self.done) for d, sem in dma.items()}
34	    def __enter__(self):
35	        self.guard.__enter__()
36	        return self
37	    def __exit__(self, *error):
38	        return self.guard.__exit__(*error)
~~~

The section lines showed two semaphore sets and no need for particular engines. The clears can also sit on pool inside the section that calls project, which the grep put at tail.py line 31. The question for tail.py: does that section already use pool, and which last calls name q_diag and ones?

~~~text
$ cat -n src/opt350/tail.py | sed -n '1,60p'
1	from concourse import mybir
2	from src.common.gemm import accumulate, fold_senders
3	from src.common.norm import normalize
4	from src.opt350 import attention
5	from src.opt350.config import B, EPS, HB, KB
6	ALU, ACT = mybir.AluOpType, mybir.ActivationFunctionType
7	def block(a):
8	    return slice(128 * a, 128 * a + 128)
9	def parts(k, s, o, n, pairs, x):
10	    ps = k.arena.bank(0)[:, 0:KB * B].rearrange("p (a t) -> p a t", t=B)
11	    for a in range(KB):
12	        mm = accumulate(k.nc, ps[:, a, :], pairs(a))
13	    s.dve.after(s.pe, s.pe.up(mm))
14	    s.dve.up(k.nc.vector.scalar_tensor_tensor(o.part[n][:], x[:], 0.125, ps, ALU.mult, ALU.add))
15	def wide(columns):
16	    return columns.unsqueeze(2).to_broadcast([128, KB, B])
17	def whole(k, s, o, n, bias, gain, shift):
18	    nc, dve = k.nc, s.dve
19	    ps = k.arena.bank(1)[:, 0:KB * B]
20	    dve.after(s.pe, fold_senders(k, s, ps, o.got[n]))
21	    total = lambda out: nc.vector.tensor_tensor(out[:], ps.rearrange("p (a t) -> p a t", t=B), wide(k.op.span(bias, KB)), ALU.add)
22	    step = dve, dve.up(total(o.zb))
23	    dve.up(total(o.z))
24	    dve.after(dve)
25	    normalize(k, s, o.z, o.zb, o.work, o.sq, o.stat[:], (2, 3), EPS, [step] * KB, ((0, KB),))
26	    dve.after(dve)
27	    dve.up(nc.vector.tensor_tensor(o.work[:], o.work[:], wide(k.op.span(gain, KB)), ALU.mult))
28	    dve.after(dve)
29	def mix(k, o):
30	    with k.sections.open("o_mix") as s:
31	        attention.attend(k, s, o, attention.project(k, s, o))
32	        s.pe.after(s.dve)
33	        parts(k, s, o, 0, lambda a: [(o.w["o"][:, block(a)], o.mix[:])], o.xT)
34	        s.pe.last(*(o.w[n] for n in "qkvo"), o.xT, o.q_diag, o.kT, o.qk, o.ones, o.p16, o.new, o.v_past, o.pT, o.mix, k.consts.eye, k.consts.all32, k.arena.psum)
35	        s.act.last(o.p, o.small, o.pT, k.arena.psum)
36	        s.dve.last(o.q, o.k, o.v, o.q_two, o.qk, o.q_diag, o.small, o.p, o.p16, o.new, o.vnew, o.mix, o.xT, o.part[0], k.op.cols, k.consts.all32, k.arena.psum)
37	def ffn(k, o):
38	    nc = k.nc
39	    with k.sections.open("o_ffn") as s:
40	        pe, act, dve = s.pe, s.act, s.dve
41	        whole(k, s, o, 0, "b_o", "g_a", "b_a")
42	        pe.after(dve, dve.up(nc.vector.tensor_tensor(o.x1b[:], o.work[:], wide(k.op.span("b_a", KB)), ALU.add)))
43	        dve.up(nc.vector.tensor_tensor(o.x1[:], o.work[:], wide(k.op.span("b_a", KB)), ALU.add))
44	        for b in range(HB):
45	            ps = k.arena.bank(4 + b)[:, 0:B]
46	            act.after(pe, pe.up(accumulate(nc, ps, [(o.w["up"][:, a, block(b)], o.x1b[:, a, :]) for a in range(KB)])))
47	            act.up(nc.scalar.activation(o.hid[:, b, :], ps, ACT.Relu, bias=k.op.col("b_up", b)))
48	        pe.after(act)
49	        dve.after(dve)
50	        parts(k, s, o, 1, lambda a: [(o.w["down"][:, b, block(a)], o.hid[:, b, :]) for b in range(HB)], o.x1)
51	        s.pe.last(o.w["up"], o.w["down"], o.x1b, o.hid, o.got[0], o.zb, o.sq, k.consts.eye, k.consts.ones, k.arena.psum)
52	        s.act.last(o.work, o.sq, o.stat, o.hid, k.op.cols, k.arena.psum)
53	        s.dve.last(o.z, o.zb, o.work, o.stat, o.x1, o.x1b, o.part[1], k.op.cols, k.arena.psum)
54	def result(k, o):
55	    nc = k.nc
56	    with k.sections.open("o_result") as s:
57	        pe, act, dve = s.pe, s.act, s.dve
58	        whole(k, s, o, 1, "b_down", "g_m", "b_m")
59	        pe.after(dve, dve.up(nc.vector.tensor_tensor(o.x1b[:], o.work[:], wide(k.op.span("b_m", KB)), ALU.add)))
60	        for half, e in ((0, act), (1, dve)):
~~~

Tail.py lines 29 to 36 answer: o_mix uses pe, act and dve in its visible last calls; those of pe and dve name q_diag, and pe's also names ones. The clears move into project on pool, and dve waits for them before the diagonal. Does the kernel then pass, with the transposes of k_past still in the vae's pause?

The message names a read of v_w_k in spread_out, which v_keys calls (src/vae/attention.py line 45), on bytes last written through o_q_diag. src/opt350/attention.py line 9 clears q_diag at 33408 + 1056 = 34464, and 24 x 48 bf16 values take 2304 bytes per partition, to 36768. v_w_k begins at 7936 + 24576 + 4096 = 36608, so 160 bytes overlap, and the rest lies on v_w_q. ones, at 33408 + 3360 + 1024 = 37792, lies in v_w_k too. The line in third that calls turn_keys before attention.keys set it off: the clears, once after vae.run, now come between the loads of schedule.py line 81 and the reads.

~~~diff
--- a/src/opt350/attention.py
+++ b/src/opt350/attention.py
@@ -6,8 +6,6 @@
 def turn_keys(k, o):
     nc = k.nc
     with k.sections.open("o_keys") as s:
-        s.pool.up(nc.gpsimd.memset(o.q_diag[:], 0.0))
-        s.pool.up(nc.gpsimd.memset(o.ones[:], 1.0))
         for j in range(3):
             ps = k.arena.bank_bf(3 + j).rearrange("p (i l t) -> p i l t", i=4, l=2)
             for i in range(4):
@@ -17,11 +15,13 @@
                         mm = nc.tensor.transpose(ps[64 * h:64 * h + 64, i, l, :], block, k.consts.eye[:])
             s.act.after(s.pe, s.pe.up(mm))
             s.act.up(nc.scalar.copy(o.kT[:, 4 * j:4 * j + 4], ps))
-        s.pool.last(o.q_diag, o.ones)
         s.pe.last(o.k_past, k.consts.eye, k.arena.psum)
         s.act.last(o.kT, k.arena.psum)
 def project(k, s, o):
     nc, dve = k.nc, s.dve
+    s.pool.up(nc.gpsimd.memset(o.q_diag[:], 0.0))
+    s.pool.up(nc.gpsimd.memset(o.ones[:], 1.0))
+    s.pool.last(o.q_diag, o.ones)
     for i, n in enumerate("qkv"):
         s.pe.up(accumulate(nc, k.arena.bank(1 + i)[:, 0:B], [(o.w[n][:, a, :], o.xT[:, a, :]) for a in range(KB)]))
     for i, (n, out) in enumerate((("q", o.q), ("k", o.k), ("v", o.v))):
@@ -30,6 +30,7 @@
     two = lambda t: t[:].unsqueeze(2).to_broadcast([128, B, 2])
     head = k.consts.head32.unsqueeze(1).to_broadcast([128, B, 2])
     flat = o.q_diag[:].rearrange("p b c -> p (b c)")
+    dve.after(s.pool)
     diagonal = bass.AP(flat.tensor, flat.offset, [flat.ap[0], [2 * B + 2, B], [1, 2]])
     dve.after(dve)
     s.pe.after(dve, dve.up(nc.vector.tensor_tensor(diagonal, two(o.q), head, ALU.mult)))
~~~

The kernel likely passes: both clears follow the vae's last reads of v_w_q and v_w_k, dve waits for pool before it writes the diagonal, and pe reads q_diag and ones after waits on dve. Semaphore set reuse and the stream order were not read to the end.

~~~text
tile_stack_deberta_vae_musicgen_opt350.py: 41 modules, 1859 lines
Relative error of output 0 in the simulator: 2.821e-03
Relative error of output 1 in the simulator: 3.690e-03
Relative error of output 2 in the simulator: 4.603e-03
Relative error of output 3 in the simulator: 8.626e-03
1 passed
~~~

The fix was run again with one part left out at a time (lines of the changed kernel):
- src/opt350/attention.py:9: needed; without it: E   concourse.bass_interp.WorkerFailure: Worker process crashed during simulation: 2 (exit code 1), 3 (exit code 1), 5 (exit code 1), 6 (exit code 1), 7 (exit code 1), 8 (exit code 1)
- src/opt350/attention.py:20: needed; without it: E   AssertionError: nothing counted yet
- src/opt350/attention.py:25: needed; without it: E   concourse.bass_interp.WorkerFailure: Worker process crashed during simulation: 2 (exit code 1), 3 (exit code 1), 4 (exit code 1), 5 (exit code 1), 6 (exit code 1), 7 (exit code 1), 8 (exit code 1)
- src/opt350/attention.py:33: needed; without it: E   concourse.bass_interp.WorkerRaceCondition: Worker process crashed during simulation: 2 (exit code 1), 3 (exit code 1), 4 (exit code 1), 5 (exit code 1), 7 (exit code 1), 8 (exit code 1)

## Why

The change calls turn_keys of src/opt350/attention.py after the second convolution, before the vae's attention.keys. Besides transposing k_past, turn_keys cleared q_diag and set ones. q_diag occupies 34464 to 36768, v_w_q 32512 to 36608, and v_w_k starts at 36608; ones, at 37792, lies in v_w_k too. Worker 3 stopped on a read of v_w_k potentially conflicting with o_q_diag. With both memsets moved into project, inside o_mix, and a dve wait on pool before the diagonal, the kernel passed; without that wait it ended in a WorkerRaceCondition. The runs do not isolate the overlaps of ones with v_w_k or of q_diag with v_w_q.

In both passing versions the memsets of q_diag and ones followed the vae's reads of v_w_q and v_w_k in program order; in the change as first checked they preceded those reads.

Read before the verdict: src/deberta/attention.py:1-80, src/deberta/attention.py:80-158, src/deberta/plan.py:1-60, src/opt350/attention.py:1-34, src/common/arena.py:1-40.
